# Will this change to a Trainium2 kernel pass its check?

The kernel runs 3 model parts in a row (ditxl, bertb, codegen350) on the 8 cores of one Trainium2 chip. It is written with Tile and Bass and kept as a source tree under src/, which a build step joins into one file. The check builds it, runs it in the instruction-level simulator with the race detector on, and compares the outputs with a reference. The source before the change passes.

## The change

~~~diff
--- a/src/bertb/ff.py
+++ b/src/bertb/ff.py
@@ -2,15 +2,15 @@
 from src.common.norm_t import Norm, affine, center, copies, mean_pe, scaled, variance
 from src.common.stream import RING
 from src.bertb import config as c
-UP, DOWN, STATS = (3, 0, 1), (4, 5), (6, 7)
+UP, DOWN, STATS = (0, 3, 1), (4, 5), (6, 7)
 PER = c.HC // 3
 def up(k):
     t, s, pe, act = k.t, k.s, k.pe, k.act
     pe.wait_ge(s.rows_u, 16)
     at = lambda q, i: k.bank(UP[q])[:, c.L * i : c.L * i + c.L]
     for q in range(3):
-        if q == 2:
-            pe.wait_ge(s.up_act, 9)
+        if q:
+            pe.wait_ge(s.up_act, 7 + q)
         for i in range(PER):
             m = PER * q + i
             pe.matmul(at(q, i), t.b_up[:], t.ident[: c.HC, m : m + 1].to_broadcast([c.HC, c.L]), start=i == 0, stop=False, skip_group_check=True)
--- a/src/bertb/out.py
+++ b/src/bertb/out.py
@@ -1,11 +1,10 @@
 from src.common import exchange
 from src.common.kernel import BF
 from src.bertb import config as c
-BANK = 2
-def rows(k):
+def rows(k, bank):
     t, s, pe, act = k.t, k.s, k.pe, k.act
     pe.wait_ge(s.bd_dve, 11)
-    ps = k.bank(BANK, dt=BF)[: c.L, : c.D]
+    ps = k.bank(bank, dt=BF)[: c.L, : c.D]
     for f in range(c.KC):
         last = pe.transpose(ps[:, 128 * f : 128 * f + 128], t.b_y[:, f, :], t.ident[:])
     last.then_inc(s.br_pe, 1)
--- a/src/codegen350/ff.py
+++ b/src/codegen350/ff.py
@@ -6,7 +6,7 @@
     t, s, pe = k.t, k.s, k.pe
     ps = k.bank(HID)[:, : 4 * c.B].rearrange("p (m b) -> p m b", m=4)
     if first == 0:
-        pe.wait_ge(s.late_f, 32)
+        pe.wait_ge(s.late_u, 16)
     for m in range(first, last_chunk):
         for j in range(c.KC):
             last = pe.matmul(ps[:, m, :], t.c_wup[:, j, 128 * m : 128 * m + 128], t.c_hT[:, j, :], start=j == 0, stop=j == c.KC - 1)
--- a/src/codegen350/load.py
+++ b/src/codegen350/load.py
@@ -9,14 +9,13 @@
     return tile[:], src.rearrange("b h (p two) e -> (h p) b (two e)", two=2)
 def keys(k, i):
     issue(k, c.KEYS[i], [piece(k, "k_past", i, (k.t.c_k0, k.t.c_k1, k.t.c_k2, k.t.c_k3)[i])])
-COUNTS = {"late_v": 96}
+COUNTS = {"late_f": 16, "late_v": 96}
 def qkv(k):
     for i, n in enumerate("qkv"):
         k.sp.dma_start(k.t.c_wqkv[:, i], k.ins["codegen350_w_" + n].rearrange("(k p) n -> p k n", p=128)).then_inc(k.s.late_q, 16)
-def ff(k):
-    for n in ("up", "down"):
-        dst = k.t.c_wup if n == "up" else k.t.c_wdn
-        k.sp.dma_start(dst[:], k.ins["codegen350_w_" + n].rearrange("(k p) n -> p k n", p=128)).then_inc(k.s.late_f, 16)
+def ff(k, i):
+    dst, name = ((k.t.c_wup, "w_up"), (k.t.c_wdn, "w_down"))[i]
+    k.sp.dma_start(dst[:], k.ins["codegen350_" + name].rearrange("(k p) n -> p k n", p=128)).then_inc((k.s.late_u, k.s.late_f)[i], 16)
 def values(k, i):
     k.sp.dma_start(*piece(k, "v_past", i, (k.t.c_v0, k.t.c_v1, k.t.c_v2, k.t.c_v3)[i])).then_inc(k.s.late_v, 16)
 def out(k):
--- a/src/common/sems.py
+++ b/src/common/sems.py
@@ -11,5 +11,5 @@
 CODEGEN350 = (
     "rows_c cr_pe cr_dve ck_pe ck_act ck_dve x_hand_c cl_pe cl_dve cl_act cq_pe cq_dve cq_act cs_pe cs_dve cs_act cf_pe cf_act cf_dve x_part x_out"
 ).split()
-NAMES = ["su_pool", "su_fix", "enda", "got0", "end", "got1", "end2", "late_q", "late_f", "late_v", "sent", "sent_h2", "sent_ff", "sent0", "own0", "sent1", "own1", "at_pe", "at_max", "at_row", "at_exp", "at_pv", "at_mix", *DITXL, *BERTB, *CODEGEN350, *STREAM]
+NAMES = ["su_pool", "su_fix", "enda", "got0", "end", "end2", "late_q", "late_u", "late_f", "late_v", "sent", "sent_h2", "sent_ff", "sent0", "own0", "sent1", "own1", "at_pe", "at_max", "at_row", "at_exp", "at_pv", "at_mix", *DITXL, *BERTB, *CODEGEN350, *STREAM]
 
--- a/src/plan.py
+++ b/src/plan.py
@@ -41,10 +41,10 @@
 assert received_end <= EARLY_AT + 2 * 6912 and k0_end <= MIDDLE_AT and weights_end <= k0_at and over_wo_end <= ff_at and k1_end <= ff_at + 10368
 assert c_acts_end <= k2_at and acts_end <= FIRST_AT, (c_acts_end - k2_at, acts_end - FIRST_AT)
 assert FREE >= 0, FREE
-LOADED = {"late_v": {"c_v0", "c_v1", "c_v2", "c_v3", "c_wo"}}
-LATE = LOADED["late_v"]
-NEW = {"c_nmax", "c_mrow", "c_ps", "c_dd", "c_u", "c_mix", "c_part", "b_out"}
+LOADED = {"late_f": {"c_wdn"}, "late_v": {"c_v0", "c_v1", "c_v2", "c_v3", "c_wo"}}
+LATE = LOADED["late_f"] | LOADED["late_v"]
+NEW = {"c_nmax", "c_mrow", "c_ps", "c_dd", "c_u", "c_mix", "c_part"}
 SUM = {"c_part", "c_pr", "c_blk", "c_y", "ident"}
 FIRST = {n for n, *_ in PLAN} - LATE - NEW - SUM | {"ident"}
-SECOND = NEW | LATE | {"c_sb", "c_nm", "c_p", "c_xm", "c_z", "c_v", "c_hid", "c_wdn", "c_hrow", "c_fr", "c_bdn", "ones", "ident", "b_y"}
+SECOND = NEW | LATE | {"c_sb", "c_nm", "c_p", "c_xm", "c_z", "c_v", "c_hid", "c_hrow", "c_fr", "c_bdn", "ones", "ident"}
 
--- a/src/schedule.py
+++ b/src/schedule.py
@@ -49,27 +49,29 @@
     down.down(k, 0, 6, 9)
     down.total(k, 0, 0), bqkv.hand_over(k, 0)
     down.total(k, 0, 1), bqkv.hand_over(k, 1)
-    for m in range(3):
+    for m in range(2):
         up.late(k, m, m + 1), up.gelu(k, 1, m, m + 1)
     k.act.preload_act_table_set("natural_log_exp_and_others")
 def bertb(k):
     bqkv.products(k), bqkv.empty(k)
     bheads.run(k, lambda: (down.total(k, 0, 2), boproj.residual(k)))
     boproj.send_mix(k, 8)
+    up.late(k, 2, 3)
+    k.pe.wait_ge(k.s.up_act, 6)
     up.late(k, 3, 1)
     k.pe.wait_ge(k.s.at_mix, 8)
     keys.turns(k, 0, (0, 4, 5))
     keys.turned(k, k.pe, 3)
     boproj.project(k)
+    k.pe.wait_ge(k.s.up_act, 7)
     up.late(k, 4, 2, 0, 4)
     boproj.ln_start(k)
     up.late(k, 4, 2, 4)
     boproj.ln_end(k)
-    k.pe.wait_ge(k.s.up_act, 8)
-    warm(k, 3, 3)
+    warm(k, 0, 6)
     rot.ranks(k), rot.masks(k)
     k.act.preload_act_table(ACT.Gelu_apprx_tanh)
-    up.gelu(k, 1, 3, 1), up.gelu(k, 1, 4, 2)
+    up.gelu(k, 1, 2, 3), up.gelu(k, 1, 3, 1), up.gelu(k, 1, 4, 2)
     ff.up(k), ff.residual(k)
     k.act.preload_act_table_set("natural_log_exp_and_others")
     keys.turns(k, 3, (6, 7))
@@ -90,16 +92,18 @@
     keys.turns(k, 8, (4,))
     k.pe.wait_ge(k.s.cr_dve, rot.COLUMNS)
     keys.turns(k, 9, (5,))
-    keys.turned(k, k.pe, 7)
-    keys.turns(k, 10, (6, 7))
-    keys.turned(k, k.pe, 12)
+    bout.rows(k, 3)
+    keys.turned(k, k.pe, 10)
     down.residual(k, 1)
 def codegen350(k):
     cqkv.ln_start(k)
     down.down(k, 1, 7, 9)
     cqkv.ln_end(k)
+    k.pe.wait_ge(k.s.dn_dve, 18)
+    k.pe.wait_ge(k.s.br_act, 1)
+    keys.turns(k, 10, (1, 2))
     k.pe.wait_ge(k.s.cr_dve, rot.ROT)
-    k.pe.wait_ge(k.s.dn_dve, 18)
+    keys.turned(k, k.pe, 12)
     cqkv.products(k)
     k.act.preload_act_table(ACT.Gelu_apprx_tanh)
     cff.up(k, 0, 2)
@@ -113,10 +117,8 @@
 def codegen350_end(k):
     scores.maximum(k)
     k.pe.wait_ge(k.s.ro_act, 4)
-    bout.rows(k)
     scores.exps(k)
     cff.share_start(k)
-    k.pe.wait_ge(k.s.br_act, 1)
     scores.values(k)
     cff.share(k)
 def program(k):
@@ -128,7 +130,7 @@
                 for out, src in pairs:
                     nc.sync.dma_start(out, src)
     used = lambda names: [v[:] for n, v in vars(t).items() if n in names]
-    first = {(s.enda, 1): used(FIRST) + [k.psum[:]], (s.got0, 1): [k.y0[:, :]]}
+    first = {(s.enda, 1): used(FIRST) + [k.psum[:]], (s.got0, 1): [k.y0[:, :], k.y1[:, :]]}
     for n, tensors in LOADED.items():
         first[getattr(s, n), COUNTS[n]] = used(tensors)
     with tc.tile_critical(name="layers", done=first):
@@ -141,13 +143,12 @@
         k.dve.wait_ge(s.ck_act, 6)
         k.dve.memset(t.c_nm[:], 0.0).then_inc(s.enda, 1)
         exchange.wait_rank0(k.sp, [s.x_y0_0, s.x_y0_1], 2, s.sent0, s.own0)
+        exchange.wait_rank0(k.sp, [s.x_y1_0], 1, s.sent1, s.own1)
         k.sp.nop().then_inc(s.got0, 1)
-    store((k.outs[0][:, :], k.y0[:, :]))
-    with tc.tile_critical(name="codegen350", done={(s.end, 1): used(SECOND) + [k.psum[:]], (s.got1, 1): [k.y1[:, :]]}):
+    store((k.outs[0][:, :], k.y0[:, :]), (k.outs[1][:, :], k.y1[:, :]))
+    with tc.tile_critical(name="codegen350", done={(s.end, 1): used(SECOND) + [k.psum[:]]}):
         codegen350_end(k)
         k.dve.memset(t.c_nm[:], 0.0).then_inc(s.end, 1)
-        exchange.wait_rank0(k.sp, [s.x_y1_0], 1, s.sent1, s.own1)
-        k.sp.nop().then_inc(s.got1, 1)
     with tc.tile_critical(name="sum", done={(s.end2, 1): used(SUM) + [k.psum[:]]}):
         cff.finish(k)
         k.sp.wait_ge(s.x_out, exchange.RECV)
@@ -155,5 +156,5 @@
         k.pool.wait_ge(s.sent, 10 * exchange.SENT)
         k.pool.wait_ge(s.sent_h2, 6 * exchange.SENT)
         k.pool.wait_ge(s.sent_ff, 6 * exchange.SENT)
-    store((k.outs[2].rearrange("t (r f) -> t r f", r=8), t.c_y[:]), (k.outs[1][:, :], k.y1[:, :]))
+    store((k.outs[2].rearrange("t (r f) -> t r f", r=8), t.c_y[:]))
 
--- a/src/stream_order.py
+++ b/src/stream_order.py
@@ -27,11 +27,12 @@
     g.qkv(k)
     wait(s.up_pe, 10)
     g.keys(k, 1)
+    wait(s.bu_pe, 3)
+    g.ff(k, 0)
     wait(s.x_hand_c, RECV)
-    g.ff(k)
     wait(s.bd_pe, 2)
     for i in range(4):
         g.values(k, i)
-    g.out(k)
+    g.ff(k, 1), g.out(k)
     wait(s.late_v, 96)
 
~~~

## Review

The diff moves work across banks and critical sections and reorders calls. Which calls stand before and after the moved ones in the first 80 lines of src/schedule.py?

~~~text
$ cat -n src/schedule.py | sed -n '1,80p'
1	from concourse import mybir
2	from src.bertb import ff, qkv as bqkv
3	from src.bertb import heads as bheads
4	from src.bertb import oproj as boproj
5	from src.bertb import out as bout
6	from src.codegen350 import ff as cff
7	from src.codegen350 import keys, rot, scores
8	from src.codegen350 import qkv as cqkv
9	from src import stream_order as stream
10	from src.codegen350.load import COUNTS
11	from src.plan import FIRST, LOADED, SECOND, SUM
12	from src.common import exchange, setup
13	from src.common.warm import warm
14	from src.ditxl import columns, down, heads, ln1, load, mod, oproj, out, own, qkv, up
15	BF, ACT = mybir.dt.bfloat16, mybir.ActivationFunctionType
16	def first_vectors(k):
17	    mod.silu(k)
18	    load.short_rows(k)
19	    columns.first_biases(k, 6)
20	    mod.first(k, 7)
21	    load.late_rows(k)
22	def start(k):
23	    k.act.preload_act_table_set("exp_and_others")
24	    setup.constants(k)
25	    load.early(k)
26	    qkv.fixed(k)
27	    mod.cond(k, 7)
28	    k.act.preload_act_table_set("natural_log_exp_and_others")
29	    ln1.ln1(k, lambda: first_vectors(k), lambda: mod.first_total(k, 7))
30	    mod.first_columns(k, 7)
31	    mod.apply_first(k)
32	def ditxl(k):
33	    heads.run(k)
34	    oproj.send_mix(k)
35	    mod.second_total(k, 4)
36	    own.own_rows(k, 4)
37	    bqkv.columns(k, 4)
38	    oproj.project(k, 0), oproj.ln2_start(k, 0), oproj.ln2_end(k, 0), oproj.send_h2(k, 0)
39	    oproj.project(k, 1)
40	    up.up(k, 0)
41	    oproj.ln2_start(k, 1)
42	    up.up(k, 1)
43	    oproj.ln2_end(k, 1), oproj.send_h2(k, 1)
44	    k.act.preload_act_table(ACT.Gelu_apprx_tanh)
45	    up.up(k, 2)
46	    bqkv.fixed(k)
47	    down.residual(k, 0)
48	    down.down(k, 0, 0, 6)
49	    down.down(k, 0, 6, 9)
50	    down.total(k, 0, 0), bqkv.hand_over(k, 0)
51	    down.total(k, 0, 1), bqkv.hand_over(k, 1)
52	    for m in range(3):
53	        up.late(k, m, m + 1), up.gelu(k, 1, m, m + 1)
54	    k.act.preload_act_table_set("natural_log_exp_and_others")
55	def bertb(k):
56	    bqkv.products(k), bqkv.empty(k)
57	    bheads.run(k, lambda: (down.total(k, 0, 2), boproj.residual(k)))
58	    boproj.send_mix(k, 8)
59	    up.late(k, 3, 1)
60	    k.pe.wait_ge(k.s.at_mix, 8)
61	    keys.turns(k, 0, (0, 4, 5))
62	    keys.turned(k, k.pe, 3)
63	    boproj.project(k)
64	    up.late(k, 4, 2, 0, 4)
65	    boproj.ln_start(k)
66	    up.late(k, 4, 2, 4)
67	    boproj.ln_end(k)
68	    k.pe.wait_ge(k.s.up_act, 8)
69	    warm(k, 3, 3)
70	    rot.ranks(k), rot.masks(k)
71	    k.act.preload_act_table(ACT.Gelu_apprx_tanh)
72	    up.gelu(k, 1, 3, 1), up.gelu(k, 1, 4, 2)
73	    ff.up(k), ff.residual(k)
74	    k.act.preload_act_table_set("natural_log_exp_and_others")
75	    keys.turns(k, 3, (6, 7))
76	    ff.down(k)
77	    keys.turned(k, k.pe, 5)
78	    ff.ln_start(k)
79	    down.down(k, 1, 0, 2)
80	    ff.ln_end(k)
~~~

Lines 52 to 73 place up.late, warm and the gelus. Hazards opened so far: PSUM banks of up.late, moved turns in banks 1 and 2. What does the rest of src/schedule.py order?

~~~text
$ cat -n src/schedule.py | sed -n '80,159p'
80	    ff.ln_end(k)
81	    cqkv.hand_over(k)
82	    k.pool.wait_ge(k.s.x_hand_c, exchange.RECV)
83	    out.rows(k, 0)
84	    down.down(k, 1, 2, 7)
85	    rot.rotation(k, 5)
86	    k.pe.wait_ge(k.s.bd_act, 5)
87	    k.pe.wait_ge(k.s.ro_act, 1)
88	    keys.turns(k, 5, (6, 7, 0))
89	    k.pe.wait_ge(k.s.ro_act, 2)
90	    keys.turns(k, 8, (4,))
91	    k.pe.wait_ge(k.s.cr_dve, rot.COLUMNS)
92	    keys.turns(k, 9, (5,))
93	    keys.turned(k, k.pe, 7)
94	    keys.turns(k, 10, (6, 7))
95	    keys.turned(k, k.pe, 12)
96	    down.residual(k, 1)
97	def codegen350(k):
98	    cqkv.ln_start(k)
99	    down.down(k, 1, 7, 9)
100	    cqkv.ln_end(k)
101	    k.pe.wait_ge(k.s.cr_dve, rot.ROT)
102	    k.pe.wait_ge(k.s.dn_dve, 18)
103	    cqkv.products(k)
104	    k.act.preload_act_table(ACT.Gelu_apprx_tanh)
105	    cff.up(k, 0, 2)
106	    scores.scores(k)
107	    cff.up(k, 2, 4), cff.gelu(k)
108	    k.act.preload_act_table_set("natural_log_exp_and_others")
109	    k.pe.wait_ge(k.s.cq_dve, 4)
110	    for p in range(3):
111	        down.total(k, 1, p)
112	    out.rows(k, 1)
113	def codegen350_end(k):
114	    scores.maximum(k)
115	    k.pe.wait_ge(k.s.ro_act, 4)
116	    bout.rows(k)
117	    scores.exps(k)
118	    cff.share_start(k)
119	    k.pe.wait_ge(k.s.br_act, 1)
120	    scores.values(k)
121	    cff.share(k)
122	def program(k):
123	    tc, nc, s, t = k.tc, k.nc, k.s, k.t
124	    k.y0, k.y1 = nc.dram_tensor("y0_rows", [768, 1152], BF), nc.dram_tensor("y1_rows", [384, 768], BF)
125	    def store(*pairs):
126	        for arm in tc.SwitchCoreId([mybir.EngineType.SP], n=128):
127	            if arm.logical % 8 == 0:
128	                for out, src in pairs:
129	                    nc.sync.dma_start(out, src)
130	    used = lambda names: [v[:] for n, v in vars(t).items() if n in names]
131	    first = {(s.enda, 1): used(FIRST) + [k.psum[:]], (s.got0, 1): [k.y0[:, :]]}
132	    for n, tensors in LOADED.items():
133	        first[getattr(s, n), COUNTS[n]] = used(tensors)
134	    with tc.tile_critical(name="layers", done=first):
135	        stream.stream(k)
136	        start(k)
137	        ditxl(k)
138	        bertb(k)
139	        codegen350(k)
140	        k.dve.wait_ge(s.ro_act, 4)
141	        k.dve.wait_ge(s.ck_act, 6)
142	        k.dve.memset(t.c_nm[:], 0.0).then_inc(s.enda, 1)
143	        exchange.wait_rank0(k.sp, [s.x_y0_0, s.x_y0_1], 2, s.sent0, s.own0)
144	        k.sp.nop().then_inc(s.got0, 1)
145	    store((k.outs[0][:, :], k.y0[:, :]))
146	    with tc.tile_critical(name="codegen350", done={(s.end, 1): used(SECOND) + [k.psum[:]], (s.got1, 1): [k.y1[:, :]]}):
147	        codegen350_end(k)
148	        k.dve.memset(t.c_nm[:], 0.0).then_inc(s.end, 1)
149	        exchange.wait_rank0(k.sp, [s.x_y1_0], 1, s.sent1, s.own1)
150	        k.sp.nop().then_inc(s.got1, 1)
151	    with tc.tile_critical(name="sum", done={(s.end2, 1): used(SUM) + [k.psum[:]]}):
152	        cff.finish(k)
153	        k.sp.wait_ge(s.x_out, exchange.RECV)
154	        k.sp.nop().then_inc(s.end2, 1)
155	        k.pool.wait_ge(s.sent, 10 * exchange.SENT)
156	        k.pool.wait_ge(s.sent_h2, 6 * exchange.SENT)
157	        k.pool.wait_ge(s.sent_ff, 6 * exchange.SENT)
158	    store((k.outs[2].rearrange("t (r f) -> t r f", r=8), t.c_y[:]), (k.outs[1][:, :], k.y1[:, :]))
~~~

The order of the bertb stage is known from lines 55 to 96 of src/schedule.py; not all of the banks are. Which PSUM banks and which semaphore counts do up.late and up.gelu use in src/ditxl/up.py?

~~~text
$ cat -n src/ditxl/up.py | sed -n '1,70p'
1	from src.common import exchange
2	from src.common.kernel import ACT
3	from src.common.stream import RING
4	from src.ditxl import config as c
5	BANKS = (1, 2, 3, 6, 7)
6	def up(k, p):
7	    t, s, pe = k.t, k.s, k.pe
8	    if p == 0:
9	        pe.wait_ge(k.ring[c.WUP % RING], 16 * (c.WUP // RING + 1))
10	    pe.wait_ge(getattr(s, f"x_h2_0{p}"), exchange.RECV)
11	    for m, n in enumerate(c.CHUNKS):
12	        for j in range(3 * p, 3 * p + 3):
13	            last = pe.matmul(k.bank(BANKS[m])[:n, :384], t.d_wup[:, j, 128 * m : 128 * m + n], t.d_h2a0[:, :, j, :], start=j == 0, stop=j == c.KC - 1)
14	        if p == c.PIECES - 1:
15	            last.then_inc(s.up_pe, 1)
16	    if p == c.PIECES - 1:
17	        for m in range(5):
18	            gelu(k, 0, m, BANKS[m])
19	def gelu(k, u, m, bank):
20	    t, s, act, n = k.t, k.s, k.act, c.CHUNKS[m]
21	    act.wait_ge(s.up_pe, 5 * u + m + 1)
22	    act.activation(t.d_hid[:n, m, :], k.bank(bank)[:n, :384], ACT.Gelu_apprx_tanh, bias=t.d_cols[:n, c.B_UP + m : c.B_UP + m + 1]).then_inc(s.up_act, 1)
23	def late(k, m, bank, first=0, last_chunk=c.KC):
24	    t, s, pe, n = k.t, k.s, k.pe, c.CHUNKS[m]
25	    if m == 0:
26	        for p in range(c.PIECES):
27	            pe.wait_ge(getattr(s, f"x_h2_1{p}"), exchange.RECV)
28	        k.act.wait_ge(s.dn_pe, 9)
29	    for j in range(first, last_chunk):
30	        last = pe.matmul(k.bank(bank)[:n, :384], t.d_wup[:, j, 128 * m : 128 * m + n], t.d_h2a1[:, :, j, :], start=j == 0, stop=j == c.KC - 1)
31	    if last_chunk == c.KC:
32	        last.then_inc(s.up_pe, 1)
~~~

The order of the bertb stage is known; the waits inside the feed-forward stage are not. Which counts of up_act and which banks does src/bertb/ff.py use on each engine?

~~~text
$ cat -n src/bertb/ff.py | sed -n '1,75p'
1	from src.common.kernel import ACT, ALU
2	from src.common.norm_t import Norm, affine, center, copies, mean_pe, scaled, variance
3	from src.common.stream import RING
4	from src.bertb import config as c
5	UP, DOWN, STATS = (3, 0, 1), (4, 5), (6, 7)
6	PER = c.HC // 3
7	def up(k):
8	    t, s, pe, act = k.t, k.s, k.pe, k.act
9	    pe.wait_ge(s.rows_u, 16)
10	    at = lambda q, i: k.bank(UP[q])[:, c.L * i : c.L * i + c.L]
11	    for q in range(3):
12	        if q == 2:
13	            pe.wait_ge(s.up_act, 9)
14	        for i in range(PER):
15	            m = PER * q + i
16	            pe.matmul(at(q, i), t.b_up[:], t.ident[: c.HC, m : m + 1].to_broadcast([c.HC, c.L]), start=i == 0, stop=False, skip_group_check=True)
17	    for q in range(3):
18	        for i in range(PER):
19	            m = PER * q + i
20	            if m % 6 == 0:
21	                n = c.WUP[m // 6]
22	                w = (t.b_wup0, t.b_wup1, t.b_wup2, t.b_wup3)[m // 6]
23	                pe.wait_ge(k.ring[n % RING], 16 * (n // RING + 1))
24	            for j in range(c.KC):
25	                if m == 0:
26	                    pe.wait_ge(s.bo_dve, 7 + j)
27	                last = pe.matmul(at(q, i), w[:, j, 128 * (m % 6) : 128 * (m % 6) + 128], t.b_x1[:, j, :], start=False, stop=j == c.KC - 1, skip_group_check=True)
28	        last.then_inc(s.bu_pe, 1)
29	        act.wait_ge(s.bu_pe, q + 1)
30	        act.activation(t.b_hid[:, PER * q : PER * q + PER, :], k.bank(UP[q])[:, : PER * c.L].rearrange("p (m l) -> p m l", l=c.L), ACT.Gelu_apprx_tanh).then_inc(s.bu_act, 1)
31	def residual(k):
32	    t, s, dve = k.t, k.s, k.dve
33	    dve.wait_ge(s.bo_dve, 12)
34	    dve.tensor_tensor(t.b_x1b[:], t.b_x1[:], t.b_cols[:, c.B_DOWN : c.B_DOWN + 6].unsqueeze(2).to_broadcast([128, c.KC, c.L]), ALU.add).then_inc(s.bd_dve, 1)
35	def down(k):
36	    t, s, pe, dve = k.t, k.s, k.pe, k.dve
37	    for q in range(3):
38	        pe.wait_ge(s.bu_act, q + 1)
39	        for n in ((0, 1), (2,), (3,))[q]:
40	            n = c.WDN[n]
41	            pe.wait_ge(k.ring[n % RING], 16 * (n // RING + 1))
42	        for f in range(c.KC):
43	            out = k.bank(DOWN[f // 3])[:, c.L * (f % 3) : c.L * (f % 3) + c.L]
44	            for j in range(PER * q, PER * q + PER):
45	                w = (t.b_wdn0, t.b_wdn1, t.b_wdn2, t.b_wdn3)[j // 6]
46	                last = pe.matmul(out, w[:, j % 6, 128 * f : 128 * f + 128], t.b_hid[:, j, :], start=j == 0 and f % 3 == 0, stop=j == c.HC - 1, skip_group_check=True)
47	            if q == 2 and f % 3 == 2:
48	                last.then_inc(s.bd_pe, 1)
49	    dve.wait_ge(s.bd_dve, 1)
50	    for g in range(2):
51	        dve.wait_ge(s.bd_pe, g + 1)
52	        f = slice(3 * g, 3 * g + 3)
53	        out = k.bank(DOWN[g])[:, : 3 * c.L].rearrange("p (f l) -> p f l", l=c.L)
54	        dve.tensor_tensor(t.b_r[:, f, :], out, t.b_x1b[:, f, :], ALU.add).then_inc(s.bd_dve, 1)
55	def ln(k):
56	    t, s = k.t, k.s
57	    return Norm(t.b_r[:], t.b_rb[:], t.b_c[:], t.b_sq[:], t.b_rstd[:], t.b_t[:], t.eps5[:], c.D, STATS, (s.bd_pe, s.bd_dve, s.bd_act), {"pe": 2, "dve": 1, "act": 0})
58	def ln_start(k):
59	    m = ln(k)
60	    copies(k, m, 2), mean_pe(k, m, 2), center(k, m, 2)
61	def ln_end(k):
62	    m, t = ln(k), k.t
63	    variance(k, m, 2), scaled(k, m, 2), affine(k, m, 2, t.b_y[:], t.b_cols[:, c.G_M : c.G_M + 6], t.b_cols[:, c.B_M : c.B_M + 6])
~~~

The moved keys.turns call now names banks 1 and 2, from step 10 on. How does src/codegen350/keys.py choose banks, count its semaphores and guard the overwrites?

~~~text
$ cat -n src/codegen350/keys.py | sed -n '1,70p'
1	from src.common.kernel import BF
2	from src.common.stream import RING
3	from src.codegen350 import config as c
4	GROUPS = c.B // c.GROUP
5	def tile(k, b):
6	    t = k.t
7	    return (t.c_k0, t.c_k1, t.c_k2, t.c_k3)[b // c.PIECE], b % c.PIECE
8	def key_t(k, b):
9	    v, i = tile(k, b)
10	    return v[:, i, :]
11	ORDER = (6, 7, 8, 9, 10, 11, 0, 1, 2, 3, 4, 5)
12	def turn(k, r, bank):
13	    s, pe, engine = k.s, k.pe, (k.act, k.dve)[r % 2]
14	    first = c.GROUP * ORDER[r]
15	    v, i = tile(k, first)
16	    if i == 0:
17	        n = c.KEYS[first // c.PIECE]
18	        pe.wait_ge(k.ring[n % RING], 16 * (n // RING + 1))
19	    ps = k.bank(bank, dt=BF)
20	    for b in range(c.GROUP):
21	        last = pe.transpose(ps[:, 128 * b : 128 * b + 128], v[:, i + b, :], k.t.ident[:])
22	    last.then_inc(s.ck_pe, 1)
23	    engine.wait_ge(s.ck_pe, r + 1)
24	    out, src = v[:, i : i + c.GROUP, :], ps.rearrange("p (b n) -> p b n", n=128)
25	    if engine is k.act:
26	        engine.copy(out, src).then_inc(s.ck_act, 1)
27	    else:
28	        engine.tensor_copy(out, src).then_inc(s.ck_dve, 1)
29	def turns(k, first, banks):
30	    for i, bank in enumerate(banks):
31	        turn(k, first + i, bank)
32	def turned(k, engine, n):
33	    engine.wait_ge(k.s.ck_act, (n + 1) // 2)
34	    engine.wait_ge(k.s.ck_dve, n // 2)
~~~

The moved call bout.rows now takes bank 3 and runs before the key turns end. What does src/bertb/out.py do with that bank?

~~~text
$ cat -n src/bertb/out.py | sed -n '1,40p'
1	from src.common import exchange
2	from src.common.kernel import BF
3	from src.bertb import config as c
4	BANK = 2
5	def rows(k):
6	    t, s, pe, act = k.t, k.s, k.pe, k.act
7	    pe.wait_ge(s.bd_dve, 11)
8	    ps = k.bank(BANK, dt=BF)[: c.L, : c.D]
9	    for f in range(c.KC):
10	        last = pe.transpose(ps[:, 128 * f : 128 * f + 128], t.b_y[:, f, :], t.ident[:])
11	    last.then_inc(s.br_pe, 1)
12	    act.wait_ge(s.br_pe, 1)
13	    act.copy(t.b_out[:], ps).then_inc(s.br_act, 1)
14	    k.pool.wait_ge(s.br_act, 1)
15	    exchange.to_rank0(k, lambda r: k.y1[c.L * r : c.L * (r + 1), :], t.b_out[:], s.x_y1_0, s.sent1, s.own1)
~~~

bout.rows in bank 3 sits between down(k, 1, 2, 7) and down(k, 1, 7, 9). Hazard: which banks does src/ditxl/down.py use, and does any wait keep its chunks apart from that transpose and its copy?

~~~text
$ cat -n src/ditxl/down.py | sed -n '1,70p'
1	from src.common import exchange
2	from src.common.kernel import ALU
3	from src.common.stream import RING
4	from src.ditxl import config as c
5	BANKS = ((0, 4, 5), (1, 2, 3))
6	SUM_BANKS = ((6, 7, 6), (1, 2, 1))
7	def down(k, u, first, last_chunk):
8	    t, s, pe, dve = k.t, k.s, k.pe, k.dve
9	    if first == 0:
10	        if u == 0:
11	            for i in (c.WDN, c.WDN + 1):
12	                pe.wait_ge(k.ring[i % RING], 16 * (i // RING + 1))
13	            pe.wait_ge(s.op_act, 12)
14	        else:
15	            dve.wait_ge(s.sent_ff, 3 * exchange.SENT)
16	    for m in range(first, last_chunk):
17	        if m >= 3:
18	            pe.wait_ge(s.dn_dve, 9 * u + m - 2)
19	        ps = k.bank(BANKS[u][m % 3])[:, :384]
20	        for j, n in enumerate(c.CHUNKS):
21	            if m == 0:
22	                pe.wait_ge(s.up_act, 5 * u + j + 1)
23	            mm = pe.matmul(ps, t.d_wdn[:n, j, 128 * m : 128 * m + 128], t.d_hid[:n, j, :], start=j == 0, stop=j == 4)
24	        mm.then_inc(s.dn_pe, 1)
25	        dve.wait_ge(s.dn_pe, 9 * u + m + 1)
26	        dve.tensor_copy(t.d_part[:, :, m, :], ps.rearrange("p (s l) -> p s l", s=8)).then_inc(s.dn_dve, 1)
27	        if m % 3 == 2:
28	            p = m // 3
29	            k.pool.wait_ge(s.dn_dve, 9 * u + m + 1)
30	            f = slice(m - 2, m + 1)
31	            exchange.scatter(k, (t.d_pr0, t.d_pr1)[u][:, :, f, :], t.d_part[:, :, f, :], getattr(s, f"x_ff_{u}{p}"), "R p S m l -> S p R m l", s.sent_ff)
32	def residual(k, u):
33	    t, dve = k.t, k.dve
34	    dve.tensor_tensor(t.d_r[:, u], t.d_r[:, u], t.d_mbd[:].unsqueeze(2).to_broadcast([128, c.KC, c.L]), ALU.add).then_inc(k.s.rd_dve, 1)
35	def total(k, u, p):
36	    t, s, pe, dve = k.t, k.s, k.pe, k.dve
37	    ps = k.bank(SUM_BANKS[u][p])[:, : 3 * c.L]
38	    f = slice(3 * p, 3 * p + 3)
39	    pe.wait_ge(getattr(s, f"x_ff_{u}{p}"), exchange.RECV)
40	    if u == 0:
41	        pe.wait_ge(s.up_act, 5)
42	    else:
43	        pe.wait_ge(s.dn_dve, 18)
44	    if p == 2:
45	        pe.wait_ge(s.rd_dve, 10 * u + 4)
46	    for r in range(8):
47	        mm = pe.matmul(ps, t.ident[:], (t.d_pr0, t.d_pr1)[u][:, r, f, :], start=r == 0, stop=r == 7)
48	    mm.then_inc(s.rd_pe, 1)
49	    dve.wait_ge(s.rd_pe, 3 * u + p + 1)
50	    if p == 0:
51	        dve.wait_ge(s.rd_dve, 10 * u + 1)
52	    for m in range(3):
53	        j = 3 * p + m
54	        dve.scalar_tensor_tensor(t.d_y[:, u, j, :], ps[:, c.L * m : c.L * m + c.L], t.d_mod[:, 3, j : j + 1], t.d_r[:, u, j, :], ALU.mult, ALU.add).then_inc(s.rd_dve, 1)
~~~

src/ditxl/down.py lines 16 to 19 put chunk 8 in bank 3 with a wait for dn_dve 15. The wait for br_act 1 in the change stands after down 7 to 9, so chunk 8 may overwrite bank 3 under act.copy. Turns 10 and 11 now use banks 1 and 2 ahead of cqkv.products, and used 6 and 7 before. What banks and waits does src/codegen350/qkv.py have?

~~~text
$ cat -n src/codegen350/qkv.py | sed -n '1,80p'
1	from src.common import exchange
2	from src.common.kernel import ALU
3	from src.common.norm_t import Norm, affine, center, mean_pe, scaled, variance
4	from src.codegen350 import config as c
5	BANKS = {"q": 0, "k": 4, "v": 5, "qr": 1, "kr": 2}
6	STATS = (6, 7)
7	def hand_over(k):
8	    k.pool.wait_ge(k.s.bd_dve, 11)
9	    exchange.gather(k, k.t.c_ya[:], k.t.b_y[:], k.s.x_hand_c, "R p k l -> S p R k l")
10	def ln(k):
11	    t, s = k.t, k.s
12	    base = {"pe": 0, "dve": 1, "act": -1}
13	    return Norm(t.c_x[:], t.c_x[:], t.c_c[:], t.c_sq[:], t.c_rstd[:], t.c_t[:], t.eps5[:], c.D, STATS, (s.cl_pe, s.cl_dve, s.cl_act), base, c.SUMS)
14	def ln_start(k):
15	    t, s, m = k.t, k.s, ln(k)
16	    k.dve.wait_ge(s.x_hand_c, exchange.RECV)
17	    for i in range(2):
18	        k.dve.tensor_copy(t.c_x[:, :, 48 * i : 48 * i + 48], t.c_ya[:, 6 + i, :, :]).then_inc(s.cl_dve, 1)
19	    k.pe.wait_ge(s.cl_dve, 2)
20	    mean_pe(k, m, 1), center(k, m, 1)
21	def ln_end(k):
22	    t, s, m = k.t, k.s, ln(k)
23	    variance(k, m, 1), scaled(k, m, 1)
24	    affine(k, m, 1, t.c_hT[:], t.b_cols[:, 46:54], t.b_cols[:, 54:62], [j % c.XC for j in range(c.KC)])
25	    k.dve.tensor_scalar(t.c_xm[:], t.c_x[:], t.c_first[:], None, ALU.mult).then_inc(s.cl_dve, 1)
26	def products(k):
27	    t, s, pe, dve, act = k.t, k.s, k.pe, k.dve, k.act
28	    for i, n in enumerate("qkv"):
29	        ps = k.bank(BANKS[n])[:, : c.B]
30	        if i == 0:
31	            pe.wait_ge(s.late_q, 48)
32	        for j in range(c.KC):
33	            if i == 0:
34	                pe.wait_ge(s.cl_dve, 5 + j)
35	            last = pe.matmul(ps, t.c_wqkv[:, i, j, :], t.c_hT[:, j, :], start=j == 0, stop=j == c.KC - 1)
36	        last.then_inc(s.cq_pe, 1)
37	    act.wait_ge(s.cq_pe, 3)
38	    for h in range(2):
39	        act.copy(t.c_v[:, h, :], k.bank(BANKS["v"])[64 * h : 64 * h + 64, : c.B]).then_inc(s.cq_act, 1)
40	    qr = k.bank(BANKS["qr"])[:, : 4 * c.B].rearrange("p (i b) -> p i b", i=4)
41	    kr = k.bank(BANKS["kr"])[:, : 2 * c.B].rearrange("p (h b) -> p h b", h=2)
42	    dve.wait_ge(s.cq_pe, 1)
43	    dve.tensor_copy(t.c_q[:], k.bank(BANKS["q"])[:, : c.B]).then_inc(s.cq_dve, 1)
44	    pe.wait_ge(s.cq_dve, 1)
45	    for i in range(4):
46	        last = pe.matmul(qr[:, i, :], t.c_rot4[:, i, :], t.c_q[:], start=True, stop=True)
47	    last.then_inc(s.cq_pe, 1)
48	    dve.wait_ge(s.cq_pe, 2)
49	    dve.tensor_copy(t.c_k[:], k.bank(BANKS["k"])[:, : c.B]).then_inc(s.cq_dve, 1)
50	    dve.wait_ge(s.cq_pe, 4)
51	    dve.tensor_copy(t.c_qbd[:], qr).then_inc(s.cq_dve, 1)
52	    pe.wait_ge(s.cq_dve, 2)
53	    for h in range(2):
54	        last = pe.matmul(kr[:, h, :], t.c_rot4[:, 2 * h, :], t.c_k[:], start=True, stop=True)
55	    last.then_inc(s.cq_pe, 1)
56	    dve.wait_ge(s.cq_pe, 5)
57	    dve.wait_ge(s.cq_dve, 3)
58	    own = t.c_qbd[:64].rearrange("p (h r) b -> p h r b", h=2)[:, :, 0, :]
59	    dve.tensor_mul(t.c_z[:], own, kr[:64]).then_inc(s.cq_dve, 1)
~~~

The norm helpers own the PE, DVE and Activation steps of the layer norms in banks STATS. What order and counts does src/common/norm_t.py give?

~~~text
$ cat -n src/common/norm_t.py | sed -n '1,80p'
1	from src.common.kernel import ACT, ALU
2	class Norm:
3	    def __init__(self, r, rb, c, sq, rstd, t, eps, width, banks, sems, base, sums=None):
4	        self.r, self.rb, self.c, self.sq, self.rstd, self.t, self.eps, self.width = r, rb, c, sq, rstd, t, eps, width
5	        self.banks, self.pe, self.dve, self.act, self.base = banks, *sems, base
6	        self.chunks, self.tokens = r.shape[1], r.shape[2]
7	        self.sums = list(range(self.chunks)) if sums is None else sums
8	def copies(k, m, groups):
9	    n = m.chunks // groups
10	    for g in range(groups):
11	        k.act.wait_ge(m.dve, m.base["dve"] + g + 1)
12	        k.act.copy(m.rb[:, n * g : n * g + n, :], m.r[:, n * g : n * g + n, :]).then_inc(m.act, 1)
13	def mean_pe(k, m, groups):
14	    n = m.chunks // groups
15	    ps = k.bank(m.banks[0])[:, : m.tokens]
16	    for i, j in enumerate(m.sums):
17	        if i < m.chunks and i % n == 0:
18	            k.pe.wait_ge(m.act, m.base["act"] + i // n + 1)
19	        last = k.pe.matmul(ps, k.t.ones[:], m.rb[:, j, :], start=i == 0, stop=i == len(m.sums) - 1)
20	    last.then_inc(m.pe, 1)
21	def center(k, m, groups):
22	    shape = [128, m.chunks, m.tokens]
23	    ps = k.bank(m.banks[0])[:, : m.tokens].unsqueeze(1).to_broadcast(shape)
24	    k.dve.wait_ge(m.pe, m.base["pe"] + 1)
25	    k.dve.wait_ge(m.dve, m.base["dve"] + groups)
26	    k.dve.scalar_tensor_tensor(m.c, ps, 1.0 / m.width, m.r, ALU.mult, ALU.subtract, reverse1=True).then_inc(m.dve, 1)
27	    k.act.wait_ge(m.dve, m.base["dve"] + groups + 1)
28	    k.act.activation(m.sq, m.c, ACT.Square, scale=float(m.width) ** -0.5).then_inc(m.act, 1)
29	def variance(k, m, groups):
30	    ps = k.bank(m.banks[1])[:, : m.tokens]
31	    k.pe.wait_ge(m.act, m.base["act"] + groups + 1)
32	    for i, j in enumerate(m.sums):
33	        last = k.pe.matmul(ps, k.t.ones[:], m.sq[:, j, :], start=i == 0, stop=i == len(m.sums) - 1)
34	    last.then_inc(m.pe, 1)
35	    k.act.wait_ge(m.pe, m.base["pe"] + 2)
36	    k.act.activation(m.rstd, ps, ACT.Ln, bias=m.eps).then_inc(m.act, 1)
37	    k.act.wait_ge(m.act, m.base["act"] + groups + 2)
38	    k.act.activation(m.rstd, m.rstd, ACT.Exp, scale=-0.5).then_inc(m.act, 1)
39	def scaled(k, m, groups):
40	    k.dve.wait_ge(m.act, m.base["act"] + groups + 3)
41	    k.dve.tensor_mul(m.t, m.c, m.rstd.unsqueeze(1).to_broadcast([128, m.chunks, m.tokens])).then_inc(m.dve, 1)
42	def affine(k, m, groups, out, gain, bias, of=None):
43	    k.dve.wait_ge(m.dve, m.base["dve"] + groups + 2)
44	    for j in range(out.shape[1]):
45	        i = j if of is None else of[j]
46	        k.dve.tensor_scalar(out[:, j, :], m.t[:, i, :], gain[:, j : j + 1], bias[:, j : j + 1], ALU.mult, ALU.add).then_inc(m.dve, 1)
~~~

Between bout.rows and chunk 8 only the printed PE waits were seen; a helper could add one. Does src/common/kernel.py add waits in bank() or in the engine objects?

~~~text
$ cat -n src/common/kernel.py | sed -n '1,60p'
1	from types import SimpleNamespace
2	from concourse import mybir
3	from src.common.arena import BANK, place_all
4	from src.common.stream import NAMES as STREAM
5	BF, F32 = mybir.dt.bfloat16, mybir.dt.float32
6	ALU, ACT, AX = mybir.AluOpType, mybir.ActivationFunctionType, mybir.AxisListType
7	class Kernel:
8	    def __init__(self, tc, ins, outs, sems, plan, psum):
9	        nc = tc.nc
10	        self.tc, self.nc, self.ins, self.outs = tc, nc, ins, outs
11	        self.pe, self.act, self.dve, self.pool, self.sp = nc.tensor, nc.scalar, nc.vector, nc.gpsimd, nc.sync
12	        self.s = SimpleNamespace(**{n: tc.alloc_semaphore(n) for n in sems})
13	        self.t = place_all(nc, plan)
14	        self.psum = psum
15	        self.ring = [getattr(self.s, n) for n in STREAM]
16	    def bank(self, b, n=1, dt=F32):
17	        v = self.psum[:, b * BANK : (b + n) * BANK]
18	        return v if dt == F32 else v.bitcast(dt)
~~~

bank() adds no wait. Chunk 8 against the copy of bank 3 stays open in the printed waits. Both views start at column 0 of bank 3. The exact rule of the detector was not read.

## Verdict

1. The change moves bout.rows to bank 3 between down(1, 2, 7) and down(1, 7, 9), splits the late weight loads, delays up.late chunk 2, moves turns 10 and 11 to banks 1 and 2, and waits for y1 in the first section.
2. Before, bout.rows used bank 2 after all down chunks, in codegen350_end, and PE waited for br_act 1 before scores.values.
3. Now src/ditxl/down.py lines 5 and 19 put chunk 8 in bank 3 (8 % 3 = 2). Its PE wait is dn_dve 9 + 8 - 2 = 15, the DVE copy of chunk 5, which does not cover the Activation copy in src/bertb/out.py line 13.
4. PE waits between the transposes and chunk 8 are ck_act 5, ck_dve 5, cl_dve 2, cl_act 0, dn_dve 14 and 15. Turn 9 is the last turn before bout.rows, and turns 10 and 11 come after chunk 8, so the turns counted here all precede the copy. The wait for br_act 1 comes after chunk 8. Both views start at column 0 of bank 3.
5. Closed: up_act 6, 7, 8, 9 match gelus in banks 1, 2, 3, 1; dn_dve 18 precedes turns 10 and 11.
6. Open: how Tile applies late_f 16 to c_wdn, and completion of sent1.
7. Chunk 8 can overwrite bank 3 under the copy: a data race.

Forecast: data race.

## The check

~~~text
tile_stack_ditxl_bertb_codegen350.py: 43 modules, 1829 lines
E   concourse.bass_interp.WorkerRaceCondition: Worker process crashed during simulation: 2 (exit code 1), 3 (exit code 1), 5 (exit code 1)
E   Worker 2 raised bass_rust.PsumBankConflict: PSUM bank conflict (core 1): PE WRITE(banks) and the earlier Activation READ(banks) both use PSUM bank 3, partitions 0-31, and nothing orders them: the earlier instruction is Activation instruction #96 and engine PE is only synchronized with Activation instructions through #95. Two engines may not access one 2048-byte PSUM bank within the same 32-partition quadrant at the same time, reads included and whether or not their bytes overlap (here partitions 0-47 on Activation and 0-127 on PE): the bank is one single-ported RAM per partition and the hardware does not arbitrate. On trn2 the NEFF runs to completion and NRT reports TRAINIUM_NC_ERROR_TYPE_PSUM_COLLISION (NRT_EXEC_COMPLETED_WITH_ERR, code 1004), a colliding read can return corrupted data and a colliding Activation or DVE write is mostly dropped; measured for every pairing of a PE write, an Activation read or write and a DVE read or write in one block, clean across quadrants and across banks. Order the two with a semaphore wait, or put them on different banks. (neuron-cc's schedule
E   Prior Instruction I-4455 : ACT TensorCopy wait:S[br_pe]>=1 out=[dt.bfloat16@timed_kernel/b_out_176_set:[[768, 48], [1, 768]]] in=[dt.bfloat16@banks_set+3072:[[8192, 48], [1, 768]]]  update:S[br_act]++1 layer=timed_kernel
E   Current Instruction I-4745 :  PE Matmult wait:S[dn_dve]>=15 out=[dt.float32@banks_set+1536:[[4096, 128], [1, 384]]] in=[dt.bfloat16@timed_kernel/d_hid_156_set:[[1920, 128], [1, 384]], dt.bfloat16@timed_kernel/d_wdn_172_set+1024:[[5760, 128], [1, 128]]] start_tensor_calc=True stop_tensor_calc=False tile_size=(128, 128) tile_position=(0, 0)  layer=timed_kernel
E   Prior READ AP: PhysicalAccessPattern(ap=[[8192, 48], [1, 768]], offset=3072, dtype=dt.bfloat16, dynamic_ap_info=None, memref='banks', memsetref='banks_set', shape_register=None, bass_ap=None)
E   Current WRITE AP: PhysicalAccessPattern(ap=[[4096, 128], [1, 384]], offset=1536, dtype=dt.float32, dynamic_ap_info=None, memref='banks', memsetref='banks_set', shape_register=None, bass_ap=None)
E   Prior Instruction Traceback:
E     File "test_sim_stack_ditxl_bertb_codegen350.py", line 1161, in test_tile_stack_ditxl_bertb_codegen350
E       _rtest()
E     File "test_sim_stack_ditxl_bertb_codegen350.py", line 867, in test_tile_stack_ditxl_bertb_codegen350
E       _ret = tile_stack_ditxl_bertb_codegen350_kernel(tc, ins, outs)
E     File "src/main.py:27, in tile_stack_ditxl_bertb_codegen350_kernel
E       schedule__program(k)
E     File "src/schedule.py:140, in schedule__program
E       schedule__bertb(k)
E     File "src/schedule.py:95, in schedule__bertb
E       bertb_out__rows(k, 3)
E     File "src/bertb/out.py:12, in bertb_out__rows
E       act.copy(t.b_out[:], ps).then_inc(s.br_act, 1)
E   Current Instruction Traceback:
E     File "test_sim_stack_ditxl_bertb_codegen350.py", line 1161, in test_tile_stack_ditxl_bertb_codegen350
E       _rtest()
E     File "test_sim_stack_ditxl_bertb_codegen350.py", line 867, in test_tile_stack_ditxl_bertb_codegen350
E       _ret = tile_stack_ditxl_bertb_codegen350_kernel(tc, ins, outs)
E     File "src/main.py:27, in tile_stack_ditxl_bertb_codegen350_kernel
E       schedule__program(k)
E     File "src/schedule.py:141, in schedule__program
E       schedule__codegen350(k)
E     File "src/schedule.py:100, in schedule__codegen350
E       ditxl_down__down(k, 1, 7, 9)
E     File "src/ditxl/down.py:23, in ditxl_down__down
E       mm = pe.matmul(ps, t.d_wdn[:n, j, 128 * m : 128 * m + 128], t.d_hid[:n, j, :], start=j == 0, stop=j == 4)
E   (The other workers' errors are in this exception's `raised`, and on stderr.)
1 failed
~~~

## Finding the cause

The detector did report the copy against chunk 8: Activation instruction 96 reads bank 3, and PE is synchronized only through instruction 95. Does waiting for br_act 1 ahead of down chunks 7 and 8 cure it, and does the whole check then pass?

PsumBankConflict on core 1: the PE matmul of src/ditxl/down.py line 23 writes bank 3 while the Activation copy of src/bertb/out.py line 12 reads it, unordered. The change calls bout.rows(k, 3) at src/schedule.py line 95, ahead of down.down(k, 1, 7, 9) at line 100. Chunk 8 uses BANKS[1][2], which is bank 3, and waits for dn_dve 15, which shows that DVE has emptied chunk 5, not that Activation has copied the rows to b_out. The PE wait for br_act 1 exists, but the change places it after down.down(k, 1, 7, 9), so PE passes chunk 8 without it. Moved ahead of that call, it covers chunk 8, and the later uses of bank 3 remain covered.

~~~diff
--- a/src/schedule.py
+++ b/src/schedule.py
@@ -97,10 +97,10 @@
     down.residual(k, 1)
 def codegen350(k):
     cqkv.ln_start(k)
+    k.pe.wait_ge(k.s.br_act, 1)
     down.down(k, 1, 7, 9)
     cqkv.ln_end(k)
     k.pe.wait_ge(k.s.dn_dve, 18)
-    k.pe.wait_ge(k.s.br_act, 1)
     keys.turns(k, 10, (1, 2))
     k.pe.wait_ge(k.s.cr_dve, rot.ROT)
     keys.turned(k, k.pe, 12)
~~~

The conflict in bank 3 should go away, since PE learns of Activation instruction 96 before chunk 8. The copy waits only for br_pe 1, which PE has given earlier, so no cycle arises. The check likely passes; the tracking of c_wdn through late_f is the less certain part.

~~~text
tile_stack_ditxl_bertb_codegen350.py: 43 modules, 1829 lines
Relative error of output 0 in the simulator: 2.491e-03
Relative error of output 1 in the simulator: 5.698e-03
Relative error of output 2 in the simulator: 7.306e-03
1 passed
~~~

The fix was run again with one part left out at a time (lines of the changed kernel):
- src/schedule.py:100: needed; without it: E   concourse.bass_interp.WorkerRaceCondition: Worker process crashed during simulation: 2 (exit code 1), 3 (exit code 1), 5 (exit code 1), 6 (exit code 1), 7 (exit code 1), 8 (exit code 1)
- src/schedule.py:103: not needed, the check passes without it.

What is left of the fix, which passes:

~~~diff
--- a/src/schedule.py
+++ b/src/schedule.py
@@ -97,6 +97,7 @@
     down.residual(k, 1)
 def codegen350(k):
     cqkv.ln_start(k)
+    k.pe.wait_ge(k.s.br_act, 1)
     down.down(k, 1, 7, 9)
     cqkv.ln_end(k)
     k.pe.wait_ge(k.s.dn_dve, 18)
~~~

## Why

The change calls bout.rows(k, 3) before down.down(k, 1, 7, 9). In src/bertb/out.py Activation copies PSUM bank 3 into b_out and increments br_act; in src/ditxl/down.py chunk 8 writes bank 3 after PE waits for dn_dve 15, which counts DVE copies and not that Activation copy. The changed kernel waited for br_act 1 after chunk 8, and the run reported a PsumBankConflict in bank 3 between these two instructions. With a PE wait for br_act 1 ahead of down.down(k, 1, 7, 9) the check passed, with or without the later wait; without it the check failed in both cases.

To carry away: the kernel passed where bout.rows came after the down chunks, or where PE waited for br_act 1 before chunk 8, and failed where bout.rows used bank 3 before chunk 8 without that wait between them.

Read before the verdict: src/schedule.py:1-80, src/schedule.py:80-159, src/ditxl/up.py:1-70, src/bertb/ff.py:1-75, src/codegen350/keys.py:1-70, src/bertb/out.py:1-40, src/ditxl/down.py:1-70, src/codegen350/qkv.py:1-80, src/common/norm_t.py:1-80, src/common/kernel.py:1-60.
